# Will this change to a Trainium2 kernel pass its check?

The kernel runs 3 model parts in a row (gemma, jetmoe, whisper) on the 8 cores of one Trainium2 chip. It is written with Tile and Bass and kept as a source tree under src/, which a build step joins into one file. The check builds it, runs it in the instruction-level simulator with the race detector on, and compares the outputs with a reference. The source before the change passes.

## The change

~~~diff
--- a/src/common/exchange.py
+++ b/src/common/exchange.py
@@ -71,14 +71,15 @@
         every = [piece for parity in range(2) for _, pieces in moves(parity) for piece in pieces]
         self._sent(lane, 16, [src for _, src in every])
         self.cc.wait_inc(arrived, 16, acquire=[dst for dst, _ in every])
-    def to_root(self, slot, src, landing):
-        arrived, _ = self._begin(False)
+    def to_root(self, parts):
+        arrivals = [self._begin(False)[0] for _ in parts]
         for core in arms(self.tc, [POOL]):
-            if core.rank:
-                how = dict(dma_engine_mask=core.engines_to(0), **core.target(0))
-                self.cc.remote_dma(slot(core.rank), src, remote_sem=arrived, local_sem=None, **how)
-            else:
-                self.cc.wait_inc(arrived, increments_to_root(), acquire=landing)
+            for arrived, (slot, src, landing) in zip(arrivals, parts):
+                if core.rank:
+                    how = dict(dma_engine_mask=core.engines_to(0), **core.target(0))
+                    self.cc.remote_dma(slot(core.rank), src, remote_sem=arrived, local_sem=None, **how)
+                else:
+                    self.cc.wait_inc(arrived, increments_to_root(), acquire=landing)
         self._sent()
     def _settle_oldest(self):
         lane = self.unread[0][0]
--- a/src/common/norms.py
+++ b/src/common/norms.py
@@ -1,5 +1,4 @@
-from src.common.hw import ACT, AF, ALU, AX, P
-from src.common.products import product, take
+from src.common.hw import AF, ALU, AX
 def square_sum(nc, values, total, junk, root=None):
     how = {} if root is None else dict(scale=root)
     return nc.scalar.activation(out=junk, in_=values, func=AF.Square, accum_out=total, **how)
@@ -12,18 +11,6 @@
         accum_out=scratch[:, 0:1],
     )
     power(nc, out, scratch[:, 0:1], minus_half)
-def share_row(k, column, row, rows, exchange):
-    ps = k.psum("row", [1, P])
-    product(k.nc, ps[:], column, k.c.ident32[:])
-    written = take(k.nc, ACT, row, ps[:])
-    exchange.gather_rows(rows, row)
-    return written
-def rsqrt_of_rows(k, use, rows, eight, out, eps):
-    ps = k.psum(use, [P, 1])
-    product(k.nc, ps[:], rows[eight, :], k.c.ones32[eight, 0:1])
-    k.nc.vector.tensor_scalar_add(out[:, 0:1], ps[:], eps)
-    power(k.nc, out[:, 1:2], out[:, 0:1], k.c.minus_half[:])
-    return out[:, 1:2]
 def rsqrt_by_root(nc, out, squares, width, eps, scratch):
     nc.scalar.activation(out=scratch, in_=squares, func=AF.Sqrt, scale=1.0 / width, bias=eps)
     nc.vector.reciprocal(out, scratch)
--- a/src/gemma/body.py
+++ b/src/gemma/body.py
@@ -21,7 +21,7 @@
     transpose_x(k, t, (0, 1), DVE)
     transpose_x(k, t, (2,), ACT)
 def load_up(k):
-    load_first_group(k, "w_up", k.last_row)
+    load_first_group(k, "w_up", k.last_mean)
 def load_second_group(k):
     load_gate_up(k, 1, k.last_x1T)
 STAGES = dict(
@@ -31,7 +31,7 @@
 def tokens(k, **stages):
     return {f"{name}{t}": stage(k, t) for name, stage in stages.items() for t in range(NT)}
 def prologue(k):
-    received = [*k.k_raw, *k.v, *k.mixT, *k.rows.values(), *k.h_main, *k.h_rest]
+    received = [*k.k_raw, *k.v, *k.mixT, *k.shares.values(), *k.h_main, *k.h_rest]
     k.ex = open_exchange(k, received, 24, 6, "a")
     load_attention(k)
     load_first_group(k, "w_gate", None)
@@ -59,15 +59,15 @@
     make_gains(k)
     steps = tokens(k, o=output_projection) | {"a3": k.a3}
     order = """
-        warm:7:4 a3 o0 a3* o0* o1 share:0:y load_up o1* o2 share:1:y o2* warm:5:5 residual:0 o3 share:2:y input:0
-        o3* residual:1 share:3:y warm:6:5 share:0:x input:1 warm:4:5 residual:2 share:1:x
+        warm:7:4 a3 o0 a3* o0* share:0:y load_up o1 o1* share:1:y o2 o2* share:2:y residual:0 o3 o3* share:3:y
+        input:0 share:0:x warm:4:5 residual:1 input:1 share:1:x warm:4:5 residual:2 input:2 share:2:x
     """
     play(k, order, STAGES, steps)
 def first_units(k):
     k.hidden_tiles()
     steps = tokens(k, s=mlp_scale) | {f"u{t}": gate_up(k, 0, t, t) for t in range(NT)}
     order = """
-        u0 share:2:x input:2 u0 residual:3 u0 s0 share:3:x input:3 load_second u1 s0* u0* u1 s1 u1 s1* u1* u2 u2 u2 s2
+        u0 residual:3 input:3 share:3:x load_second u0 u0 s0 u1 s0* u0* u1 s1 u1 s1* u1* u2 u2 u2 s2
     """
     play(k, order, STAGES, steps)
     load_gate_up(k, 2, None)
--- a/src/gemma/layer.py
+++ b/src/gemma/layer.py
@@ -65,8 +65,9 @@
             setattr(self, name, tile("mid", name, [P, NT], F32))
     def mlp_tiles(self):
         tile = self.tile
-        self.row = {n: tile("mid", f"row_{n}", [P, P], F32) for n in "yx"}
-        self.rows = {n: tile("mid", f"rows_{n}", [P, P], F32) for n in "yx"}
+        each = [(n, t) for n in "yx" for t in range(NT)]
+        self.shares = {(n, t): tile("mid", f"shares_{n}{t}", [P, N_CORES, 1], F32) for n, t in each}
+        self.added = {(n, t): tile("mid", f"added_{n}{t}", [P, N_CORES + 1], F32) for n, t in each}
         self.r = [tile("late", f"r{t}", [P, 9], F32) for t in range(NT)]
         self.x1 = tile("late", "x1", [P, NT, COLS])
         self.x1T = [(tile("mid", f"x1T{t}", [P, 2, P]), tile("mid", f"x1r{t}", [16, 2, P])) for t in range(NT)]
--- a/src/gemma/oproj.py
+++ b/src/gemma/oproj.py
@@ -1,5 +1,5 @@
 from src.common.hw import ALU, BF16, DVE, P
-from src.common.norms import rsqrt_of_rows, share_row, square_sum
+from src.common.norms import rsqrt_of_parts, square_sum
 from src.common.products import accumulate, combine, scaled_sum, take_blocks, take_scaled, transpose_all
 from src.common.vectors import TokenRow, feature_blocks, one_plus, spread
 from src.gemma.config import COLS, EPS, ROOT_D
@@ -11,21 +11,22 @@
     at = 6 + "yx".index(n)
     return k.r[t][:, at : at + 1]
 def share(k, t, n):
-    at = 32 * t
-    k.last_row = share_row(k, mine(k, t, n), k.row[n][at : at + 1, :], k.rows[n][at : at + 8, :], k.ex)
+    k.ex.gather(k.shares[n, t][:], mine(k, t, n))
 def mean_share(k, values, total):
-    square_sum(k.nc, values, total, k.junk[:, 0 : values.shape[1]], ROOT_D)
+    return square_sum(k.nc, values, total, k.junk[:, 0 : values.shape[1]], ROOT_D)
 def output_projection(k, t):
     y = k.psum("y", [P, COLS], turn=t)
     pairs = [(k.mixT[t][:, i // 2, i % 2, :], k.wo[:, i, :]) for i in range(16)]
     accumulate(k.nc, y[:], pairs[:8], stop=False)
     yield
     accumulate(k.nc, y[:], pairs[8:], start=False)
-    mean_share(k, y[:], mine(k, t, "y"))
+    k.last_mean = mean_share(k, y[:], mine(k, t, "y"))
     combine(k.nc, k.yg[t][:], y[:], k.g_a2[:], ALU.mult)
 def scale(k, t, n):
-    at = 2 * "yx".index(n)
-    return rsqrt_of_rows(k, "sum_" + n, k.rows[n], slice(32 * t, 32 * t + 8), k.r[t][:, at : at + 2], EPS)
+    at = "yx".index(n)
+    r = k.r[t][:, at : at + 1]
+    rsqrt_of_parts(k.nc, r, k.shares[n, t][:, :, 0], EPS, k.added[n, t][:], k.c.minus_half[:])
+    return r
 def residual(k, t):
     r = scale(k, t, "y")
     scaled_sum(k.nc, k.x1[:, t, :], k.yg[t][:], r, k.xs[:, t, :])
--- a/src/gemma/plan.py
+++ b/src/gemma/plan.py
@@ -25,7 +25,7 @@
 )
 BANKS = dict(
     xT=(0, 1, 6), rot=7, k=2, v=3, q=(4, 5), scores=6, pT=1, mix=7,
-    gain_a=7, row=1, y=(2, 3), sum_y=0, sum_x=6, x1T=0, r2=6,
+    gain_a=7, y=(2, 3), x1T=0, r2=6,
     gate=(4, 2), up=(5, 3),
     gate_pipe=(0, 2, 4), up_pipe=(1, 3, 5),
     y2=(0, 1, 2, 3, 4, 5), sum_y2=7,
--- a/src/jetmoe/combine.py
+++ b/src/jetmoe/combine.py
@@ -1,6 +1,7 @@
 from src.common.exchange import hand_over
-from src.common.hw import P, SP, ts
+from src.common.hw import P, POOL, SP, ts
 from src.common.products import accumulate, take
+from src.common.sync import look_back
 from src.common.topology import arms
 from src.jetmoe.config import GROUPS, IN_SBUF, OWN, TB, batch_columns, in_batch
 from src.jetmoe.plan import SUM_BANKS
@@ -24,13 +25,15 @@
         accumulate(k.nc, ob, pairs, start=False, skip_group_check=True)
     for cols, ob, which in sum_places(k, g):
         take(k.nc, which, k.near[i][0:OWN, 0, cols], ob)
-def collect(k, i):
-    near, far = k.near[i], k.far[i]
-    def slot(rank):
-        if rank < IN_SBUF[i]:
-            return near[ts(rank % 2, OWN), rank // 2, :]
-        return far[ts(rank - IN_SBUF[i], OWN), :]
-    k.ex_root.to_root(slot, near[0:OWN, 0, :], [near[:]] + ([far[:, :]] if far is not None else []))
+def collect(k):
+    def part(i, near, far):
+        def slot(rank):
+            if rank < IN_SBUF[i]:
+                return near[ts(rank % 2, OWN), rank // 2, :]
+            return far[ts(rank - IN_SBUF[i], OWN), :]
+        return slot, near[0:OWN, 0, :], [near[:]] + ([far[:, :]] if far is not None else [])
+    look_back(k.nc, k.following, on=POOL)
+    k.ex_root.to_root([part(i, *both) for i, both in enumerate(zip(k.near, k.far))])
 def hand_on(k, i):
     cols, width = batch_columns(i), k.following.shape[1]
     if cols.start < width:
--- a/src/jetmoe/overflow.py
+++ b/src/jetmoe/overflow.py
@@ -29,7 +29,7 @@
 def overflow_flag(k, ps):
     product(k.nc, ps[0:1, 80:81], k.over[:], k.groups[0:N, N_CORES:N])
     k.flag = k.small("flag", [1, 1], I32)
-    k.nc.vector.tensor_scalar(k.flag[:], ps[0:1, 80:81], 1.0, None, ALU.add)
+    k.nc.vector.tensor_copy(k.flag[:], ps[0:1, 80:81])
 def recompute_dense(k):
     nc = k.nc
     k.x_all = nc.dram_tensor("dense_x", [N_CORES * T, k.x_rows.shape[1]], BF16)
--- a/src/schedule.py
+++ b/src/schedule.py
@@ -47,7 +47,7 @@
         gemma.map.close()
         moe.map.let_go()
         moe.free(*(region for region in moe.map.regions if region not in ("near", "next")))
-        whisper_body.token_path(text, lambda i: collect(moe, i), lambda: store_moe(moe))
+        whisper_body.token_path(text, lambda: collect(moe), lambda: store_moe(moe))
 def feed(moe, slots, pieces=None):
     moe.slots(*slots)
     moe.ring.feed(f"ring{slots[0]}", pieces or slots)
--- a/src/whisper/body.py
+++ b/src/whisper/body.py
@@ -25,8 +25,6 @@
 def first_residual(k):
     k.res1 = residual(k, k.xb, 4, 0, "x1")
     o_projection(k, lambda: play_units(k, "K21 T30"), lambda: play_units(k, "T31"))
-def collect_rows(k, batch):
-    k.collect(batch)
 def second_residual(k):
     k.res2 = residual(k, k.x1f, 5, 2, "x2", more=6)
 def load_middle(k, n):
@@ -38,7 +36,7 @@
     swap_c=swap_c, project=project_qkv, take_v=evacuate_v, turn=self_transposes, turn_c=self_transposes_c,
     scores=self_scores, softmax=self_softmax, turn_p=self_mix_transpose, mix=self_mix, gather_O=gather_mixO,
     gather_C=gather_mixC, residual1=first_residual, residual2=second_residual, load_middle=load_middle,
-    settle=settle_units, collect=collect_rows, fold_cq=fold_cq, spread_cq=spread_cq, cross_q=cross_q, swap_cq=swap_cq, swap_k=swap_k,
+    settle=settle_units, fold_cq=fold_cq, spread_cq=spread_cq, cross_q=cross_q, swap_cq=swap_cq, swap_k=swap_k,
     q_tiles=cross_q_tiles, qc_tile=cross_qc_tile, swap_v=swap_v, cross_scores=cross_scores,
     cross_softmax=cross_softmax, norm=cross_norm, turn_cross=cross_transpose, spread_norm=cross_spread,
 )
@@ -69,14 +67,14 @@
     more_constants(k)
     evacuate_qk(k)
     order = """
-        swap_c collect:0 project:2 turn T00 T01 scores:0 scores:1 take_v k_bias K00a K01a warm:2:0 softmax:0 softmax:1
+        swap_c project:2 turn T00 T01 scores:0 scores:1 take_v k_bias K00a K01a warm:2:0 softmax:0 softmax:1
         turn_p:0:1 warm:1:0 mix:0:1 gather_O K00b turn_c T10 scores:2 T11 softmax:2 K01b T20 turn_p:2 warm:1:4
-        mix:2 gather_C collect:1
+        mix:2 gather_C
     """
     play_units(k, order)
 def keys(k):
     order = """
-        row_tables late_constants K10 K11 T21 load_middle:0 M0 own K20 residual1 collect:2 norms K30 load_middle:1
+        row_tables late_constants K10 K11 T21 load_middle:0 M0 own K20 residual1 norms K30 load_middle:1
         T40 K31 fold_cq
     """
     play_units(k, order)
@@ -124,7 +122,7 @@
     k.registers()
     mask(k)
     connect(k)
-    k.collect = collect
+    collect()
     k.vn = k.tile("w_out", "vn", [128, NF, 320])
     k.late = late_weights(k)
     self_attention(k)
--- a/src/whisper/mlp.py
+++ b/src/whisper/mlp.py
@@ -100,7 +100,7 @@
 def gather_output(k, seen):
     own = take(k.nc, DVE, k.OUT[:, 0, :], k.yc[:])
     no_wait(k.tc, own, k.mark["cleared"], "ordered through rstd")
-    k.ex.to_root(lambda rank: k.OUT[:, rank, :], k.yc[:], [k.OUT[:]])
+    k.ex.to_root([(lambda rank: k.OUT[:, rank, :], k.yc[:], [k.OUT[:]])])
     for tile in seen:
         look_back(k.nc, tile)
     look_back(k.nc, *k.mem, *k.w_ck, *k.w_qkv, k.w_oO, k.w_oC, k.rowsB, k.rowsO, k.b_cv, k.b_cq, k.b_up)
~~~

## Review

The diff removes share_row, rsqrt_of_rows, k.last_row and collect:i, and calls rsqrt_of_parts, to_root with a list and gather on k.shares. Which lines of src/ define or still use these names, and is the flag of recompute_dense compared with a value that depended on the removed add of 1.0?

~~~text
$ grep -rnE 'rsqrt_of_parts|share_row|rsqrt_of_rows|last_row|last_mean|to_root|gather_rows|def gather|\.gather\(|k\.collect|\bcollect\b|k\.rows\b|k\.flag|increments_to_root|let_go|following' src
src/jetmoe/dispatch.py:26:def gathered(k):
src/jetmoe/dispatch.py:30:def gather_tile(k, b):
src/jetmoe/body.py:25:def gathered_blocks(k, first, end):
src/jetmoe/body.py:45:def connect(k, following):
src/jetmoe/body.py:46:    k.received_tiles(following)
src/jetmoe/body.py:47:    remote = [k.hs_all, k.s_recv, *k.y_recv, k.following]
src/jetmoe/body.py:111:    flag = k.nc.values_load(k.flag[:], min_val=0, max_val=N_CORES * E + E)
src/jetmoe/layer.py:28:    def received_tiles(self, following):
src/jetmoe/layer.py:30:        self.following = self.tile("next", "next_x", following)
src/jetmoe/overflow.py:31:    k.flag = k.small("flag", [1, 1], I32)
src/jetmoe/overflow.py:32:    k.nc.vector.tensor_scalar(k.flag[:], ps[0:1, 80:81], 1.0, None, ALU.add)
src/jetmoe/overflow.py:120:    x = k.tile("dense", "dense_next", k.following.shape, F32)
src/jetmoe/overflow.py:122:    k.nc.vector.tensor_copy(k.following[:], x[:])
src/jetmoe/combine.py:27:def collect(k, i):
src/jetmoe/combine.py:33:    k.ex_root.to_root(slot, near[0:OWN, 0, :], [near[:]] + ([far[:, :]] if far is not None else []))
src/jetmoe/combine.py:35:    cols, width = batch_columns(i), k.following.shape[1]
src/jetmoe/combine.py:38:        hand_over(k.ex, k.following, k.near[i][0:OWN:TB, 0, 0:n], slice(cols.start, cols.start + n))
src/whisper/cross_attn.py:70:def gather_cmix(k):
src/whisper/cross_attn.py:71:    k.ex.gather(k.CO[:], k.cmixO[:])
src/whisper/cross_attn.py:72:    k.ex.gather(k.CM[:], k.cmixC[:])
src/whisper/body.py:29:    k.collect(batch)
src/whisper/body.py:41:    settle=settle_units, collect=collect_rows, fold_cq=fold_cq, spread_cq=spread_cq, cross_q=cross_q, swap_cq=swap_cq, swap_k=swap_k,
src/whisper/body.py:72:        swap_c collect:0 project:2 turn T00 T01 scores:0 scores:1 take_v k_bias K00a K01a warm:2:0 softmax:0 softmax:1
src/whisper/body.py:74:        mix:2 gather_C collect:1
src/whisper/body.py:79:        row_tables late_constants K10 K11 T21 load_middle:0 M0 own K20 residual1 collect:2 norms K30 load_middle:1
src/whisper/body.py:123:def token_path(k, collect, store):
src/whisper/body.py:127:    k.collect = collect
src/whisper/mlp.py:100:def gather_output(k, seen):
src/whisper/mlp.py:103:    k.ex.to_root(lambda rank: k.OUT[:, rank, :], k.yc[:], [k.OUT[:]])
src/whisper/columns.py:49:    k.ex.gather(ST[:], st[:])
src/whisper/columns.py:55:def gather_x(k, half, dst):
src/whisper/self_attn.py:87:def gather_mixO(k):
src/whisper/self_attn.py:88:    k.ex.gather(k.MO[:], k.mixO[:])
src/whisper/self_attn.py:89:def gather_mixC(k):
src/schedule.py:8:from src.jetmoe.combine import collect, store as store_moe
src/schedule.py:44:    text = Whisper(program, program.outs[2], moe.following[0:TEXT_TOKENS, :])
src/schedule.py:48:        moe.map.let_go()
src/schedule.py:50:        whisper_body.token_path(text, lambda i: collect(moe, i), lambda: store_moe(moe))
src/gemma/body.py:24:    load_first_group(k, "w_up", k.last_row)
src/gemma/body.py:34:    received = [*k.k_raw, *k.v, *k.mixT, *k.rows.values(), *k.h_main, *k.h_rest]
(59 lines in all)
~~~

The flag is loaded at src/jetmoe/body.py:111 from k.flag; the print stops at 40 of 59 lines, so it did not show where rsqrt_of_parts or gather are defined, a question left open. The hunk of to_root lies in exchange.py: how do _begin and _sent pick the arrival semaphore, for one part and for several?

~~~text
$ cat -n src/common/exchange.py | sed -n '1,80p'
1	from concourse.kernels.custom_comms import collective
2	from src.common.hw import ALL, ALU, N_CORES, POOL
3	from src.common.topology import arms, increments_to_root
4	RING = 34
5	def open_exchange(k, outs, sends, lanes, stream, patient=True):
6	    program = k.program
7	    n = sends + lanes if program.exchanges else RING
8	    assert sends + lanes <= RING
9	    program.exchanges += 1
10	    block = k.tc.collective(replica_groups=ALL, shared_outs=[o[:] for o in outs], sems=n, stream=stream)
11	    return Exchange(k.tc, block, n - sends - lanes, sends, patient)
12	class Exchange:
13	    def __init__(self, tc, block, spare, sends, patient):
14	        self.tc, self.block, self.patient = tc, block, patient
15	        self.cc = block.__enter__()
16	        slots = list(self.cc.sems)[spare:]
17	        self.arrivals, self.lanes = slots[:sends], slots[sends:]
18	        self.unread = []
19	    def _begin(self, tracked):
20	        lane = None
21	        if tracked:
22	            lane = self.lanes.pop(0)
23	            self.lanes.append(lane)
24	            while self.patient and any(u[0] is lane for u in self.unread):
25	                self._settle_oldest()
26	        return self.arrivals.pop(0), lane
27	    def _sent(self, lane=None, count=0, srcs=()):
28	        if lane is not None:
29	            self.unread.append((lane, count, list(srcs)))
30	        if self.block is not None:
31	            self.block.__exit__(None, None, None)
32	            self.block = None
33	    def meet(self, *outs):
34	        self.cc.wait_entry_barrier(synchronizes=[o[:] for o in outs])
35	        self._sent()
36	    def everyone(self, dst, src, repeat=None, tracked=True, later=False, **pattern):
37	        arrived, lane = self._begin(tracked)
38	        if repeat is not None:
39	            pattern["repeat"] = repeat
40	        inc = self.cc.remote_dma_broadcast_einops(dst, src, remote_sem=arrived, local_sem=lane, **pattern)
41	        self._sent(lane, self.tc.nc.gpsimd.remote_dma_broadcast_local_sem_inc, [src])
42	        if later:
43	            return arrived, inc, dst
44	        self.arrive((arrived, inc, dst))
45	    def gather(self, dst, src):
46	        self.everyone(dst, src, _pattern("R p -> S p R", src))
47	    def gather_rows(self, dst, src):
48	        self.everyone(dst, src, _pattern("R p -> S (R p)", src))
49	    def scatter(self, dst, src, **how):
50	        return self.everyone(dst, src, rearrange=_pattern("R (S i) -> S i R", src), **how)
51	    def scatter_rows(self, dst, src, **how):
52	        sizes = dict(i=src.shape[0] // N_CORES)
53	        return self.everyone(dst, src, rearrange=_pattern("R (S i) -> S (R i)", src), sizes=sizes, **how)
54	    def scatter_blocks(self, dst, src, **how):
55	        i, blocks = src.shape[0] // N_CORES, src.rearrange("p (c f) -> p c f", c=N_CORES)
56	        return self.everyone(dst, blocks, rearrange="R (S i) c f -> S (c i) R f", sizes=dict(i=i), **how)
57	    def arrive(self, arrival):
58	        slot, inc, dst = arrival
59	        self.cc.wait_inc(slot, inc, acquire=[dst])
60	    def pair(self, moves):
61	        arrived, lane = self._begin(True)
62	        share = 16 // len(moves(0))
63	        for core in arms(self.tc, [POOL]):
64	            self.cc.remote_dma_fused(
65	                [
66	                    core.transfer(core.rank ^ flip, range(n * share, (n + 1) * share), pieces, arrived)
67	                    for n, (flip, pieces) in enumerate(moves(core.rank % 2))
68	                ],
69	                local_sem=lane,
70	            )
71	        every = [piece for parity in range(2) for _, pieces in moves(parity) for piece in pieces]
72	        self._sent(lane, 16, [src for _, src in every])
73	        self.cc.wait_inc(arrived, 16, acquire=[dst for dst, _ in every])
74	    def to_root(self, slot, src, landing):
75	        arrived, _ = self._begin(False)
76	        for core in arms(self.tc, [POOL]):
77	            if core.rank:
78	                how = dict(dma_engine_mask=core.engines_to(0), **core.target(0))
79	                self.cc.remote_dma(slot(core.rank), src, remote_sem=arrived, local_sem=None, **how)
80	            else:
~~~

The earlier print named src/jetmoe/body.py:111, where k.flag is read with values_load, and lines 45 to 47, where connect lists the remote tiles. What branch follows the load of k.flag, and which value of the flag selects it?

~~~text
$ cat -n src/jetmoe/body.py | sed -n '40,119p'
40	    )
41	    play(k, order[step], STAGES)
42	def last_tile(k):
43	    take_tile(k, TB - 1)
44	    play(k, f"norms:{TB - 1}:{TB} prepare_scales scales gathered:{ND - 1}:{ND}", STAGES)
45	def connect(k, following):
46	    k.received_tiles(following)
47	    remote = [k.hs_all, k.s_recv, *k.y_recv, k.following]
48	    k.ex = open_exchange(k, remote, SENDS, 7, "a", patient=False)
49	def shared_expert(k):
50	    order = f"""
51	        products:3 turn:0 gathered:0:4 turn:1 load_slots gathered:4:8 turn:2 gathered:8:{BLOCKS_BEFORE}
52	    """
53	    play(k, order, STAGES)
54	def gate_section(k, p):
55	    nc = k.nc
56	    with section(k.tc, "gate") as done:
57	        k.shape_reg = nc.tensor.shape_register(0)
58	        nc.tensor.move_shape([k.shape_reg], [[(1, k.n_slots)]])
59	        shared_activate(k, TB - 1, p)
60	        evacuate_gathered(k, range(BLOCKS_BEFORE, ND - 1), signal=p.blocks)
61	        gate_projection(k, p)
62	        activate_gate(k, p)
63	        used = [k.hsT, k.hs_last, k.sg_last, k.rstd, k.c.ident, k.sg, k.hT, k.gT, k.slot_rstd, *k.bank]
64	        done(p.tile3, 4, *used, *k.ring.read())
65	def up_start_section(k, p):
66	    with section(k.tc, "up_start") as done:
67	        p.up = Projection(k, p, 1)
68	        up_projection_start(k, p)
69	        done(p.started, 1, k.hT, *k.bank, *k.ring.read())
70	def up_section(k, p):
71	    with section(k.tc, "up") as done:
72	        up_projection_rest(k, p)
73	        take_shared_rows(k, p)
74	        multiply_up(k, p)
75	        done(p.sent, TB, k.s_send, k.hs_all, k.wsd)
76	        done(p.summed, TB, k.hid, k.c.zeros, *k.bank, *k.ring.read())
77	        done(p.upped, N_BANKS, k.sg, k.hT)
78	def down_section(k, p):
79	    with section(k.tc, "down") as done:
80	        for i, groups in enumerate(BATCHES):
81	            done(p.rows[groups[-1]], 2, k.y_send[i])
82	        done(p.rows[N_GROUPS - 1], 2, k.yw, k.c.ident, k.hid, *k.bank)
83	        for n, i in enumerate(k.ring.last_pieces()):
84	            done(p.spent, n + 1, k.ring.slots[i % k.ring.n])
85	        p.down = Reader(k.ring, k.nc.tensor, p, 2 * N_PIECES, len(DOWN), P, spent=p.spent)
86	        down_pieces(k, p, range(0, COMPLETE[0] + 2))
87	        turn_windows(k, p, 0)
88	        down_pieces(k, p, range(COMPLETE[0] + 2, COMPLETE[1] + 3))
89	        turn_windows(k, p, 1)
90	        down_pieces(k, p, range(COMPLETE[1] + 3, len(DOWN)))
91	        turn_windows(k, p, 2)
92	        turn_windows(k, p, 3)
93	        for which in (DVE, ACT):
94	            for groups in ((0,), (1,), (2, 3)):
95	                for g in groups:
96	                    cut_windows(k, p, g, which)
97	                for g in groups:
98	                    copy_rows(k, p, g, which)
99	        k.nc.gpsimd.wait_ge(k.ring.freed, SEND_BEHIND)
100	def routed_expert(k):
101	    p = k.p
102	    gate_section(k, p)
103	    hidden = shared_gather_send(k)
104	    load_window_starts(k)
105	    up_start_section(k, p)
106	    for arrival in hidden:
107	        k.ex.arrive(arrival)
108	    up_section(k, p)
109	    k.free("hs_all")
110	def overflow_check(k):
111	    flag = k.nc.values_load(k.flag[:], min_val=0, max_val=N_CORES * E + E)
112	    with k.tc.If(flag > 0):
113	        recompute_dense(k)
114	def down_and_sums(k, between):
115	    down_section(k, k.p)
116	    k.free(*(f"slot{i}" for i in range(k.ring.n)))
117	    k.finished_tiles()
118	    between()
119	    shared_rows_exchange(k)
~~~

exchange.py line 26 gives each transfer a fresh arrivals entry and lines 30-32 close the block at its first _sent; src/jetmoe/body.py lines 111-113 run recompute_dense when the flag exceeds 0. The diff drops the add of 1.0 in overflow_flag. What values does k.over hold in overflow.py, and does recompute_dense run on both versions?

~~~text
$ cat -n src/jetmoe/overflow.py | sed -n '1,70p'
1	import concourse.bass as bass
2	from src.common.exchange import gather_over_cores, sum_over_cores
3	from src.common.hw import AF, ALU, AX, BF16, F32, I32, N_CORES, P, SP, ts
4	from src.common.norms import rsqrt_by_root, square_sum
5	from src.common.products import accumulate, combine, product
6	from src.common.vectors import feature_blocks
7	from src.jetmoe.combine import own_terms
8	from src.jetmoe.config import CAP, D, E, EPS, ND, NF, OWN, ROWS, T, TB, WIN, batch_columns
9	N = N_CORES + 1
10	CHUNK = 256
11	def overflow_limits(k):
12	    pool = k.nc.gpsimd
13	    k.groups = k.small("groups", [P, N])
14	    pool.tensor_tensor(k.groups[:, 0:N_CORES], k.before[:, 1:N], k.before[:, 0:N_CORES], ALU.subtract)
15	    pool.memset(k.groups[:, N_CORES:N], 1.0)
16	    part = k.small("limit_i", [N, 1], I32)
17	    pool.iota(part[:], pattern=[[1, 1]], base=0, channel_multiplier=1)
18	    k.limit = k.small("limit", [N, 1], F32)
19	    pool.tensor_scalar(k.limit[:], part[:], float(N_CORES), float(CAP - WIN), ALU.is_equal, ALU.mult)
20	    pool.tensor_scalar(k.limit[:], k.limit[:], float(WIN), None, ALU.add)
21	def overflow_products(k, ps):
22	    product(k.nc, ps[0:N, 64 : 64 + E], k.groups[:], k.total[:])
23	def overflow_counts(k, ps):
24	    over = k.small("over", [N, E + 1], F32)
25	    k.nc.vector.tensor_scalar(over[:, 0:E], ps[0:N, 64 : 64 + E], k.limit[:], None, ALU.is_gt)
26	    k.nc.vector.tensor_reduce(over[:, E : E + 1], over[:, 0:E], AX, ALU.add)
27	    k.over = k.small("over16", [N, 1])
28	    k.nc.vector.tensor_copy(k.over[:], over[:, E : E + 1])
29	def overflow_flag(k, ps):
30	    product(k.nc, ps[0:1, 80:81], k.over[:], k.groups[0:N, N_CORES:N])
31	    k.flag = k.small("flag", [1, 1], I32)
32	    k.nc.vector.tensor_scalar(k.flag[:], ps[0:1, 80:81], 1.0, None, ALU.add)
33	def recompute_dense(k):
34	    nc = k.nc
35	    k.x_all = nc.dram_tensor("dense_x", [N_CORES * T, k.x_rows.shape[1]], BF16)
36	    gather_over_cores(k.tc, k.x_rows, k.x_all)
37	    part = nc.dram_tensor("dense_part", [T, D], F32)
38	    total = nc.dram_tensor("dense_total", [T, D], F32)
39	    scratch = dense_tiles(k)
40	    with k.tc.For_i(0, T, P) as t0:
41	        weight = normalize(k, scratch, t0)
42	        with k.tc.For_i(0, NF, 1) as f:
43	            hidden_block(k, scratch, f)
44	        with k.tc.For_i(0, D, CHUNK) as c0:
45	            down_chunk(k, scratch, c0, weight, part[bass.ds(t0, P), bass.ds(c0, CHUNK)])
46	    k.free("dense", "dense_w")
47	    add_owned(k, part)
48	    sum_over_cores(k.tc, part, total)
49	    replace_rows(k, total)
50	def dense_tiles(k):
51	    def tile(name, shape, dtype=BF16, region="dense"):
52	        return k.tile(region, "dense_" + name, shape, dtype)
53	    flat = k.yw[:].rearrange("p a u s r -> p (a u s r)")
54	    return dict(
55	        x=flat, sg=k.sg[:].rearrange("p f s -> p (f s)"),
56	        h=tile("h", [P, D])[:], w=[tile(f"w{m}", [P, ND, P], region="dense_w") for m in range(2)],
57	        wd=tile("wd", [P, NF, CHUNK]),
58	        gates=tile("gates", [P, E]), mine=tile("mine", [P, E], F32),
59	        **{name: tile(name, [P, 1], F32)[:] for name in ("weight", "ssq", "eps", "std", "rstd")},
60	    )
61	def normalize(k, s, t0):
62	    nc, dve, dma = k.nc, k.nc.vector, k.nc.sync.dma_start
63	    width = k.x_all.shape[1]
64	    for r in range(N_CORES):
65	        rows = s["x"][ts(r, ROWS), 0 : N_CORES * width].rearrange("i (c f) -> i c f", f=width)
66	        dma(out=rows, in_=k.x_all[bass.ds(t0 + r * T, P), :].rearrange("(c i) f -> i c f", i=ROWS))
67	    x = s["x"][:, 0:D]
68	    dma(out=s["gates"][:], in_=k.ins["gates"][bass.ds(t0, P), :])
69	    combine(nc, s["mine"][:], s["gates"][:], k.is_mine[:], ALU.mult)
70	    dve.tensor_reduce(s["weight"], s["mine"][:], AX, ALU.add)
~~~

overflow.py lines 25 to 32 give a count of overflows plus 1.0, so before the change flag > 0 is met on each run; after it, likely only on a real overflow. Lines 1-70 did not show what dense code rewrites. Now the Gemma hunks: the scales move from columns 1 and 3 of k.r to 0 and 1. Which lines read k.r by column or call scale, and where are rsqrt_of_parts and ex_root defined?

~~~text
$ grep -rnE '\.r\[|rsqrt_of_parts|ex_root|overflow_check|\.near\b|\.far\b|scale\(k, t|"near"|last_mean|load_first_group|last_x1T|def gather_x|r2\b' src
src/jetmoe/dispatch.py:14:        out=k.ssq[:, tiles], in0=k.ssq[:, tiles], scalar1=1.0 / D, scalar2=EPS, op0=ALU.mult, op1=ALU.add
src/jetmoe/body.py:110:def overflow_check(k):
src/jetmoe/body.py:121:    k.ex_root = open_exchange(k, k.finished, len(BATCHES), 0, "c")
src/jetmoe/body.py:129:    k.ex_root.meet(*k.finished)
src/jetmoe/body.py:131:    overflow_check(k)
src/jetmoe/layer.py:40:        self.near, self.far = [], []
src/jetmoe/layer.py:43:            self.near.append(self.tile("near", f"near{i}", [P, in_sbuf // 2, n]))
src/jetmoe/layer.py:44:            self.far.append(self.nc.dram_tensor(f"far{i}", [rows, n], BF16) if rows else None)
src/jetmoe/layer.py:45:        self.finished = [*self.near, *(far[:, :] for far in self.far if far is not None)]
src/jetmoe/overflow.py:118:    for i, near in enumerate(k.near):
src/jetmoe/combine.py:26:        take(k.nc, which, k.near[i][0:OWN, 0, cols], ob)
src/jetmoe/combine.py:28:    near, far = k.near[i], k.far[i]
src/jetmoe/combine.py:33:    k.ex_root.to_root(slot, near[0:OWN, 0, :], [near[:]] + ([far[:, :]] if far is not None else []))
src/jetmoe/combine.py:38:        hand_over(k.ex, k.following, k.near[i][0:OWN:TB, 0, 0:n], slice(cols.start, cols.start + n))
src/jetmoe/combine.py:41:        for i, (near, far) in enumerate(zip(k.near, k.far)) if core.rank == 0 else ():
src/whisper/layer.py:13:        self.qkc_in, self.cqc = tile("near", "qkc_in", [T, 2, 32]), tile("near", "cqc", [T, 64])
src/whisper/layer.py:16:        self.kx, self.kcr = tile("near", "kx", [P, HF]), tile("near", "kcr", [P, HF])
src/whisper/layer.py:17:        self.vr, self.vo = tile("far", "vr", [P, NF, 192]), tile("near", "vo", [P, NF, 128])
src/whisper/layer.py:18:        self.CO, self.CM = tile("near", "CO", [P, N_CORES, T]), tile("far", "CM", [64, N_CORES, TC])
src/whisper/layer.py:19:        self.ST1, self.ST2 = (tile("near", n, [T, N_CORES, 2], F32) for n in ("ST1", "ST2"))
src/whisper/columns.py:55:def gather_x(k, half, dst):
src/whisper/loads.py:52:    k.stream.section("ld_whisper2", k.next_loads, after=k.mark["x"], in_flight=lambda i: IN_FLIGHT)
src/schedule.py:49:        moe.free(*(region for region in moe.map.regions if region not in ("near", "next")))
src/gemma/down.py:26:    nc, r, got, pair = k.nc, k.r[t], k.got[t], k.pair
src/gemma/body.py:10:    load_attention, load_columns, load_down, load_first_group, load_gate_up, load_owned_gain,
src/gemma/body.py:24:    load_first_group(k, "w_up", k.last_row)
src/gemma/body.py:26:    load_gate_up(k, 1, k.last_x1T)
src/gemma/body.py:37:    load_first_group(k, "w_gate", None)
src/gemma/layer.py:73:        self.r2 = tile("mid", "r2", [P, NT, P], F32)
src/gemma/mlp.py:13:    r2 = k.r2[:, t : t + 1, :].to_broadcast([P, 3, P])
src/gemma/mlp.py:15:        lambda: combine(nc, b["gate"][:], ps["gate"][:], r2, ALU.mult),
src/gemma/mlp.py:17:        lambda: combine(nc, b["up"][:], ps["up"][:], r2, ALU.mult),
src/gemma/mlp.py:37:        done(dve, 2, ps["up"], k.r2)
src/gemma/plan.py:28:    gain_a=7, row=1, y=(2, 3), sum_y=0, sum_x=6, x1T=0, r2=6,
src/gemma/loads.py:35:def load_first_group(k, name, after):
src/gemma/oproj.py:12:    return k.r[t][:, at : at + 1]
src/gemma/oproj.py:26:def scale(k, t, n):
src/gemma/oproj.py:28:    return rsqrt_of_rows(k, "sum_" + n, k.rows[n], slice(32 * t, 32 * t + 8), k.r[t][:, at : at + 2], EPS)
src/gemma/oproj.py:30:    r = scale(k, t, "y")
src/gemma/oproj.py:43:        k.last_x1T = take_scaled(nc, DVE, b[:, j, :], ps[0:16, 2 + j, :], k.gr[:, j : j + 1])
(52 lines in all)
~~~

src/gemma/down.py:26 takes k.r[t] whole as r; the print is cut at 40 of 52 lines and shows no definition of rsqrt_of_parts, still open, while ex_root opens at src/jetmoe/body.py:121 with meet at 129. Which columns of r does down.py read or write around line 26, and could they clash with columns 0, 1, 6 and 7 used by the changed oproj.py?

~~~text
$ cat -n src/gemma/down.py | sed -n '1,62p'
1	from src.common.exchange import hand_over_blocks
2	from src.common.hw import ACT, ALU, DVE, P, SP, ts
3	from src.common.norms import power
4	from src.common.order import run
5	from src.common.products import accumulate, combine, product, scaled_sum, take
6	from src.common.topology import arms
7	from src.common.vectors import one_plus
8	from src.gemma.config import CHUNKS, COLS, D, EPS, FC, NT, OWN
9	TAKES = (DVE, ACT, DVE, ACT, ACT)
10	def send_x1(k):
11	    k.ex_out.scatter_rows(k.x1_own[:], k.x1[:])
12	def make_gain(k):
13	    k.g_m2 = one_plus(k, "late", "g_m2", k.g_m2_raw[:], [P, COLS])
14	def down(k, t, beside):
15	    part = k.parts[t % 2]
16	    if t >= 2:
17	        k.ex_out.release(part)
18	    for c, (lo, hi) in enumerate(CHUNKS):
19	        y = k.psum("y2", [P, hi - lo], turn=len(CHUNKS) * t + c)
20	        accumulate(k.nc, y[:], [(k.hid[t, n // 3][:, n % 3, :], k.w_down[n][:, lo:hi]) for n in range(FC // P)])
21	        take(k.nc, TAKES[c], part[:, lo:hi], y[:])
22	        for end in beside.get(c, ()):
23	            run(end, 1)
24	    k.ex_out.scatter_blocks(k.got[t][:], part[:])
25	def finish(k, t):
26	    nc, r, got, pair = k.nc, k.r[t], k.got[t], k.pair
27	    combine(nc, got[:, 0:4, :], got[:, 0:4, :], got[:, 4:8, :], ALU.add)
28	    combine(nc, pair[:], got[:, 0:2, :], got[:, 2:4, :], ALU.add)
29	    combine(nc, k.y2[:], pair[:, 0, :], pair[:, 1, :], ALU.add)
30	    nc.vector.tensor_tensor_reduce(
31	        out=k.rows_out[t][:], in0=k.y2[:], in1=k.y2[:], scale=1.0 / D, scalar=0.0, op0=ALU.mult, op1=ALU.add,
32	        accum_out=r[:, 8:9],
33	    )
34	    combine(nc, k.y2[:], k.y2[:], k.g_m2[:], ALU.mult)
35	    yield
36	    if k.spare is None:
37	        ps, how = k.psum("sum_y2", [P, 1])[:], {}
38	    else:
39	        ps, how = k.spare[:, t : t + 1], dict(start=False, skip_group_check=True)
40	    product(nc, ps, k.same[:].rearrange("p c i -> p (c i)"), r[:, 8:9], **how)
41	    nc.vector.tensor_scalar_add(r[:, 4:5], ps, EPS)
42	    power(nc, r[:, 5:6], r[:, 4:5], k.c.minus_half[:])
43	    scaled_sum(nc, k.rows_out[t][:], k.y2[:], r[:, 5:6], k.x1_own[:, t, :])
44	    hand_over_blocks(k.ex_out, k.next[t][:], k.rows_out[t][:])
45	    k.stream.store((k.own_rows[ts(t, P), :], k.rows_out[t][:]))
46	def store(k, t):
47	    for core in arms(k.tc, [SP]):
48	        if core.rank == 0:
49	            k.stream.store((k.out[ts(t, P), :], k.next[t][:]))
50	def keep_own(k):
51	    k.nc.vector.memset(k.own[:], 0.0)
52	    for t in range(NT):
53	        rows = k.own[32 * t : 32 * t + OWN, :].rearrange("i (c f) -> i c f", f=COLS)
54	        k.stream.store((rows, k.own_rows[ts(t, P), :].rearrange("(c i) f -> i c f", i=OWN)))
~~~

down.py lines 32 and 40 to 43 use columns 4, 5 and 8 of r, so no clash with 0, 1, 6 and 7 there. The next hazard is the order of the root exchange: src/jetmoe/body.py:121 opens it and 129 meets before overflow_check at 131. What stands between the opening, the meet and the flag branch?

~~~text
$ cat -n src/jetmoe/body.py | sed -n '108,136p'
108	    up_section(k, p)
109	    k.free("hs_all")
110	def overflow_check(k):
111	    flag = k.nc.values_load(k.flag[:], min_val=0, max_val=N_CORES * E + E)
112	    with k.tc.If(flag > 0):
113	        recompute_dense(k)
114	def down_and_sums(k, between):
115	    down_section(k, k.p)
116	    k.free(*(f"slot{i}" for i in range(k.ring.n)))
117	    k.finished_tiles()
118	    between()
119	    shared_rows_exchange(k)
120	    rows = [send_rows(k, i) for i in range(len(BATCHES))]
121	    k.ex_root = open_exchange(k, k.finished, len(BATCHES), 0, "c")
122	    for i, groups in enumerate(BATCHES):
123	        for g in groups:
124	            start_sums(k, g)
125	        k.ex.arrive(rows[i])
126	        for g in groups:
127	            finish_sums(k, g)
128	        hand_on(k, i)
129	    k.ex_root.meet(*k.finished)
130	    k.ex.settle()
131	    overflow_check(k)
~~~

Lines 121 to 131 show ex_root opened with len(BATCHES) sends and no lanes, met at 129, then overflow_check; what dense code ordered for next_x was not shown. The diff moves every collect ahead of self_attention in src/whisper/body.py. Which whisper stages stand near that point?

~~~text
$ cat -n src/whisper/body.py | sed -n '44,123p'
44	)
45	def first_stages(k):
46	    first_loads(k)
47	    first_vectors(k)
48	    small_loads(k)
49	    k.bg = kv_units(k)
50	def connect(k):
51	    received = k.received_tiles()
52	    k.ex = open_exchange(k, received, SENDS, 1, "b", patient=False)
53	    k.seen = [t for t in received if t is not k.OUT]
54	def self_attention(k):
55	    k.nc.scalar.preload_act_table_set("natural_log_exp_and_others")
56	    k.lnA, out = feature_columns(k, "tokens", k.rowsA, "lnA", "lnA", F32, NK)
57	    ln1_normalize(k)
58	    out()
59	    next_loads(k)
60	    keep_warm(k, 5, 4)
61	    ln1_transpose(k)
62	    keep_warm(k, 4, 4)
63	    constants(k)
64	    qkv_bias(k)
65	    out = residual_columns(k)
66	    project_qkv(k, 0)
67	    project_qkv(k, 1)
68	    out()
69	    more_constants(k)
70	    evacuate_qk(k)
71	    order = """
72	        swap_c collect:0 project:2 turn T00 T01 scores:0 scores:1 take_v k_bias K00a K01a warm:2:0 softmax:0 softmax:1
73	        turn_p:0:1 warm:1:0 mix:0:1 gather_O K00b turn_c T10 scores:2 T11 softmax:2 K01b T20 turn_p:2 warm:1:4
74	        mix:2 gather_C collect:1
75	    """
76	    play_units(k, order)
77	def keys(k):
78	    order = """
79	        row_tables late_constants K10 K11 T21 load_middle:0 M0 own K20 residual1 collect:2 norms K30 load_middle:1
80	        T40 K31 fold_cq
81	    """
82	    play_units(k, order)
83	    k.bg.loads += k.late
84	    order = """
85	        T41 M2 spread_cq K40 swap_k:0:4 T50 T51 K41 cross_q K50- K51- M4- v_bias- swap_cq q_tiles settle swap_k:4:6
86	    """
87	    play_units(k, order)
88	    k.kv_banks[:] = KV_BANKS[1]
89	    second_residual(k)
90	def values(k):
91	    k.bg.rate = 2
92	    order = """
93	        V00 V01 V10 V11 settle swap_v:0:2 cross_scores:0 qc_tile cross_softmax:0
94	        V20 V21 settle swap_v:2:3 cross_scores:1 cross_softmax:1
95	    """
96	    play_units(k, order)
97	    k.nc.scalar.preload_act_table_set("gelu_apprx_tanh_and_others")
98	    order = """
99	        V30 V31 settle swap_v:3:4 V40- V41- settle swap_v:4:5 norm:0 V50- V51- settle swap_v:5:6
100	        turn_cross:0:0 turn_cross:1:0 turn_cross:0:1 turn_cross:1:1 warm:1:6
101	    """
102	    play_units(k, order)
103	    cross_mix(k, [(g, f) for g in range(2) for f in range(4)] + [(0, 4), (1, 4)])
104	    play_units(k, "norm:1 spread_norm warm:1:6")
105	    cross_mix(k, [(0, 5), (1, 5)], last=True)
106	    cross_out(k)
107	    gather_cmix(k)
108	def mlp_and_output(k, store):
109	    keep_warm(k, 6, 6)
110	    fold_up(k, (0, 1, 2))
111	    co_projection(k, lambda: keep_warm(k, 2, 3))
112	    fold_up(k, (3, 4))
113	    k.stream.behind(k.bg.loads, k.mark["x2s"])
114	    store()
115	    final_residual(k)
116	    keep_warm(k, 4, 6)
117	    mlp(k)
118	    exchange_partials(k)
119	    k.ex.settle()
120	    keep_warm(k, 6, 5)
121	    reduce_columns(k)
122	    gather_output(k, k.seen)
123	def token_path(k, collect, store):
~~~

Lines 72 and 74 hold collect:0 and collect:1 in the order of self_attention before the change, while the diff calls collect() after connect and ahead of self_attention; readers of next_x and the Pool order were not shown there. The norms hunk keeps rsqrt_of_parts as likely the function above share_row. What do its parameters mean, and do the remaining functions still need the removed imports?

~~~text
$ cat -n src/common/norms.py | sed -n '1,40p'
1	from src.common.hw import ACT, AF, ALU, AX, P
2	from src.common.products import product, take
3	def square_sum(nc, values, total, junk, root=None):
4	    how = {} if root is None else dict(scale=root)
5	    return nc.scalar.activation(out=junk, in_=values, func=AF.Square, accum_out=total, **how)
6	def power(nc, out, values, minus_half):
7	    nc.gpsimd.tensor_tensor(out=out, in0=values, in1=minus_half, op=ALU.pow)
8	def rsqrt_of_parts(nc, out, parts, eps, scratch, minus_half):
9	    n = parts.shape[1]
10	    nc.vector.tensor_scalar(
11	        out=scratch[:, 1 : n + 1], in0=parts, scalar1=1.0, scalar2=eps, op0=ALU.mult, op1=ALU.add,
12	        accum_out=scratch[:, 0:1],
13	    )
14	    power(nc, out, scratch[:, 0:1], minus_half)
15	def share_row(k, column, row, rows, exchange):
16	    ps = k.psum("row", [1, P])
17	    product(k.nc, ps[:], column, k.c.ident32[:])
18	    written = take(k.nc, ACT, row, ps[:])
19	    exchange.gather_rows(rows, row)
20	    return written
21	def rsqrt_of_rows(k, use, rows, eight, out, eps):
22	    ps = k.psum(use, [P, 1])
23	    product(k.nc, ps[:], rows[eight, :], k.c.ones32[eight, 0:1])
24	    k.nc.vector.tensor_scalar_add(out[:, 0:1], ps[:], eps)
25	    power(k.nc, out[:, 1:2], out[:, 0:1], k.c.minus_half[:])
26	    return out[:, 1:2]
27	def rsqrt_by_root(nc, out, squares, width, eps, scratch):
28	    nc.scalar.activation(out=scratch, in_=squares, func=AF.Sqrt, scale=1.0 / width, bias=eps)
29	    nc.vector.reciprocal(out, scratch)
30	def rsqrt_by_exp(nc, out, variance, **eps):
31	    nc.scalar.activation(out=out, in_=variance, func=AF.Ln, scale=1.0, **eps)
32	    nc.scalar.activation(out=out, in_=out, func=AF.Exp, scale=-0.5)
33	def mean_and_variance(nc, values, out, stats, cuts):
34	    for n, (lo, hi) in enumerate(zip(cuts, cuts[1:])):
35	        last = nc.vector.bn_stats(out=stats[:, n, :], in_=values[:, lo:hi])
36	    nc.vector.bn_aggr(out=out, in_=stats)
37	    return last
38	def center_and_scale(nc, out, values, mean, rstd, parts=2):
39	    width = values.shape[1] // parts
40	    for lo in range(0, width * parts, width):
~~~

norms.py lines 10 to 14 sum the eight parts through accum_out on DVE and take the power on Pool (line 7); whether eps enters once was not shown. None of lines 1 to 40 uses a removed import outside the two removed functions. The diff adds look_back on Pool and k.last_mean as the after of load_first_group. Where does src/common define look_back, and what does it do with an after?

~~~text
$ grep -rnE '^def look_back|^def no_wait|^    (nc|engine|tc|inst|on|for|with|return|if|waits?)\b.*(on|nop|wait|dep|sync|tile)|def load_first_group|after=|after\b|def hand_over|def _pattern|wait_inc|look_back\(|remote_dma' src/common
src/common/sync.py:16:def section(tc, name, after=None):
src/common/sync.py:20:    with tc.tile_critical(name=name, done=listed) as inner:
src/common/sync.py:21:        if after is not None:
src/common/sync.py:22:            start_after(tc, inner, after)
src/common/sync.py:24:def start_after(tc, instruction, earlier, reason="(no reason given)"):
src/common/sync.py:26:    tc.add_manual_dep(instruction, earlier.ins.name, info, reason=reason)
src/common/sync.py:27:def no_wait(tc, later, earlier, reason):
src/common/sync.py:28:    tc.declare_no_dep(later.ins, earlier.ins, reason=reason)
src/common/sync.py:29:def look_back(nc, *spent, on=SP):
src/common/sync.py:33:    for n, (on, issue, sem) in enumerate(jobs):
src/common/products.py:26:    if scale is None:
src/common/stream.py:3:from src.common.sync import section, start_after
src/common/stream.py:9:    return Load([tile], [(tile[:] if dst is None else dst, src)])
src/common/stream.py:12:    return Load([tile], [(tile[:, cut], src[:, cut]) for cut in cuts])
src/common/stream.py:18:    def section(self, name, loads, after=None, in_flight=lambda i: SLOTS):
src/common/stream.py:20:        with section(self.tc, name, after) as done:
src/common/stream.py:31:    def behind(self, loads, after):
src/common/stream.py:35:                start_after(self.tc, start.ins, after, "keep bulk loads out of the exchange's way")
src/common/vectors.py:6:    return ap.rearrange("(p k) c -> p k c", p=P) if n is None else ap.rearrange("(p k) c -> p k c", k=n)
src/common/exchange.py:40:        inc = self.cc.remote_dma_broadcast_einops(dst, src, remote_sem=arrived, local_sem=lane, **pattern)
src/common/exchange.py:41:        self._sent(lane, self.tc.nc.gpsimd.remote_dma_broadcast_local_sem_inc, [src])
src/common/exchange.py:59:        self.cc.wait_inc(slot, inc, acquire=[dst])
src/common/exchange.py:64:            self.cc.remote_dma_fused(
src/common/exchange.py:73:        self.cc.wait_inc(arrived, 16, acquire=[dst for dst, _ in every])
src/common/exchange.py:79:                self.cc.remote_dma(slot(core.rank), src, remote_sem=arrived, local_sem=None, **how)
src/common/exchange.py:81:                self.cc.wait_inc(arrived, increments_to_root(), acquire=landing)
src/common/exchange.py:88:        self.cc.wait_inc(lane, sum(u[1] for u in mine), acquire_for_writing=srcs, block_collective=True)
src/common/exchange.py:98:def _pattern(rows, src):
src/common/exchange.py:105:def hand_over(exchange, x, rows, cols=slice(None)):
src/common/exchange.py:108:def hand_over_blocks(exchange, x, rows):
src/common/softmax.py:16:    nc.scalar.activation(
src/common/norms.py:5:    return nc.scalar.activation(out=junk, in_=values, func=AF.Square, accum_out=total, **how)
src/common/norms.py:28:    nc.scalar.activation(out=scratch, in_=squares, func=AF.Sqrt, scale=1.0 / width, bias=eps)
src/common/norms.py:31:    nc.scalar.activation(out=out, in_=variance, func=AF.Ln, scale=1.0, **eps)
src/common/norms.py:32:    nc.scalar.activation(out=out, in_=out, func=AF.Exp, scale=-0.5)
src/common/norms.py:48:    nc.vector.tensor_scalar(out=mean, in0=minus_mean, scalar1=-1.0, scalar2=None, op0=ALU.mult)
src/common/hw.py:24:    return {PE: nc.tensor, DVE: nc.vector, ACT: nc.scalar, POOL: nc.gpsimd, SP: nc.sync}[which]
~~~

The grep placed look_back at src/common/sync.py:29 and start_after at 24, which takes earlier.ins.name, so an ACT instruction such as k.last_mean likely fits; load_first_group and the body of hand_over were not shown. The diff calls look_back with k.following on POOL just before the root wait. What does it do on Pool?

~~~text
$ cat -n src/common/sync.py | sed -n '1,50p'
1	from contextlib import contextmanager
2	from concourse import mybir
3	from src.common.hw import SP, engine
4	class Semaphores:
5	    def __init__(self, tc):
6	        self.tc, self.held = tc, {}
7	    def get(self, name):
8	        if name not in self.held:
9	            self.held[name] = self.tc.alloc_semaphore(name)
10	        return self.held[name]
11	    def ring(self, name, n):
12	        return [self.get(f"{name}{i}") for i in range(n)]
13	    def engines(self, *names):
14	        return [self.get(f"by_{name}") for name in names]
15	@contextmanager
16	def section(tc, name, after=None):
17	    listed = {}
18	    def done(sem, value, *tiles):
19	        listed.setdefault((sem, value), []).extend(tile[:] for tile in tiles)
20	    with tc.tile_critical(name=name, done=listed) as inner:
21	        if after is not None:
22	            start_after(tc, inner, after)
23	        yield done
24	def start_after(tc, instruction, earlier, reason="(no reason given)"):
25	    info = mybir.DependencyInfo(mybir.DependencyClass.Sync, mybir.DependencyReason.DATA)
26	    tc.add_manual_dep(instruction, earlier.ins.name, info, reason=reason)
27	def no_wait(tc, later, earlier, reason):
28	    tc.declare_no_dep(later.ins, earlier.ins, reason=reason)
29	def look_back(nc, *spent, on=SP):
30	    waiter = engine(nc, on)
31	    waiter.keepalive_nop([waiter.lower_ap(tile[:]) for tile in spent])
32	def in_turn(completed, jobs, first=0):
33	    for n, (on, issue, sem) in enumerate(jobs):
34	        on.wait_ge(completed, first + n + 1)
35	        issue().then_inc(sem, 1)
36	class Signals:
37	    def __init__(self, sems, *names, **rings):
38	        self.owed = []
39	        for name in names:
40	            setattr(self, name, sems.get(name))
41	        for name, n in rings.items():
42	            setattr(self, name, sems.ring(name, n))
43	    def __call__(self, instruction, *sems):
44	        queue = [*self.owed, *sems]
45	        if queue:
46	            instruction.then_inc(queue[0], 1)
47	        self.owed = queue[1:]
~~~

sync.py lines 29 to 31 show look_back as a keepalive nop over the tile on the named engine, with no semaphore given; whether its wait covers readers was not shown. Two places to look for a lost order are waits waived by hand through no_wait (line 27) and a changed after (line 21). Which lines of src/ waive a wait, with what reason, and how does load_first_group use after?

~~~text
$ grep -rnE 'no_wait\(|declare_no_dep|start_after\(|\.section\(|def load_first_group|last_row\b|share_row|rsqrt_of_rows|rsqrt_of_parts|"row"|sum_[xy]\b|k\.rows?\[' src
src/jetmoe/dispatch.py:57:            no_wait(k.tc, done, square, "the slots' scales come from the squares already")
src/jetmoe/loads.py:17:    k.stream.section("moe_wsd", [load(k.wsd, runs(k.ins["w_sd"][:, :]))])
src/jetmoe/loads.py:24:    k.stream.section("moe_shared", [Load([k.ws], ws)])
src/whisper/mlp.py:102:    no_wait(k.tc, own, k.mark["cleared"], "ordered through rstd")
src/whisper/loads.py:24:    k.stream.section("small", [*loads, Load([k.rowsO, k.b_cv, k.b_cq, k.b_up], rest)])
src/whisper/loads.py:48:    k.stream.section("ld_whisper", [mem(0), *halves(k.w_ck, wck), *qkv[:2]])
src/whisper/loads.py:52:    k.stream.section("ld_whisper2", k.next_loads, after=k.mark["x"], in_flight=lambda i: IN_FLIGHT)
src/gemma/body.py:24:    load_first_group(k, "w_up", k.last_row)
src/gemma/plan.py:28:    gain_a=7, row=1, y=(2, 3), sum_y=0, sum_x=6, x1T=0, r2=6,
src/gemma/loads.py:29:    k.stream.section("ld", loads)
src/gemma/loads.py:34:    k.stream.section("ld_g_m2", [Load([k.g_m2_raw], blocks)])
src/gemma/loads.py:35:def load_first_group(k, name, after):
src/gemma/loads.py:36:    k.stream.section(f"ld_{name}", [main_rows(k, name, k.w_all[name, 0], slice(0, 384), 2)], after=after)
src/gemma/loads.py:48:    k.stream.section(f"ld_gu{g}", loads, after=after)
src/gemma/loads.py:50:    k.stream.section("ld_down", [load(w, k.ins["w_down"][ts(n, P), :]) for n, w in enumerate(k.w_down)])
src/gemma/oproj.py:2:from src.common.norms import rsqrt_of_rows, share_row, square_sum
src/gemma/oproj.py:15:    k.last_row = share_row(k, mine(k, t, n), k.row[n][at : at + 1, :], k.rows[n][at : at + 8, :], k.ex)
src/gemma/oproj.py:28:    return rsqrt_of_rows(k, "sum_" + n, k.rows[n], slice(32 * t, 32 * t + 8), k.r[t][:, at : at + 2], EPS)
src/common/sync.py:22:            start_after(tc, inner, after)
src/common/sync.py:24:def start_after(tc, instruction, earlier, reason="(no reason given)"):
src/common/sync.py:27:def no_wait(tc, later, earlier, reason):
src/common/sync.py:28:    tc.declare_no_dep(later.ins, earlier.ins, reason=reason)
src/common/stream.py:35:                start_after(self.tc, start.ins, after, "keep bulk loads out of the exchange's way")
src/common/norms.py:8:def rsqrt_of_parts(nc, out, parts, eps, scratch, minus_half):
src/common/norms.py:15:def share_row(k, column, row, rows, exchange):
src/common/norms.py:16:    ps = k.psum("row", [1, P])
src/common/norms.py:21:def rsqrt_of_rows(k, use, rows, eight, out, eps):
~~~

The grep showed two calls of no_wait in src/, at src/jetmoe/dispatch.py:57 and src/whisper/mlp.py:102, the second about the take of k.yc into k.OUT, two tiles in the to_root call that the diff rewrites, and src/gemma/loads.py:35-36 passing after to a section. Still open: whether look_back waits for readers, how eps enters accum_out, the body of hand_over, and the memory plan of region mid. Does the changed kernel pass the check?

## Verdict

1. The Gemma scales now come from gathered columns summed by rsqrt_of_parts, instead of rows summed on PE. The grep over src/ finds uses of share_row and rsqrt_of_rows in oproj.py, which the diff rewrites. Scales move to columns 0 and 1 of k.r; down.py:31-42 uses 4, 5 and 8, and mine uses 6 and 7, so no overlap is seen.
2. load_first_group formerly took an ACT take as after; k.last_mean is an ACT activation (norms.py:5), set before load_up in the new order. The section still carries it (loads.py:35-36).
3. power is on Pool (norms.py:7). In the new order each residual precedes the gather of its x share, so no cycle is seen there.
4. Each part of to_root takes its own arrival from exchange.py:26, and body.py:121 opens len(BATCHES) sends, so counts do not mix. ex_root has met at body.py:129. The root's wait_inc now stands ahead of self_attention; in to_root the other cores send and call no wait_inc, so a deadlock is unlikely.
5. The flag loses 1.0, so dense recomputation likely stops unless groups overflow. next_x and near then keep the sparse results. This weighs most: the sparse values were overwritten before; hand_over was not read.
6. Open: accumulation of eps, 4-byte gathers, the mid layout, and remote operations while block b is open; body.py:121-129 shows a like nesting, which proves nothing. Each is weighed as likely harmless.

Forecast: passes.

## The check

~~~text
tile_stack_gemma_jetmoe_whisper_b.py: 50 modules, 3134 lines
Relative error of output 0 in the simulator: 8.000e-03
Relative error of output 1 in the simulator: 9.048e-03
Relative error of output 2 in the simulator: 1.020e-02
1 passed
~~~

## What the pass rests on

The run passed with relative errors of 8.000e-03 to 1.020e-02, so the three outputs agree with the reference; the output shows neither whether the dense branch was taken nor what the look_back on k.following guards. The diff adds it just before to_root. Where does lib/concourse/tile.py define wait_inc and the acquire of a buffer?

~~~text
$ grep -rnE 'def wait_inc|def keepalive_nop|acquire_for_writing|block_collective|def remote_dma|def wait_entry_barrier' lib/concourse/tile.py
(library or docs, not printed)
~~~

The grep found wait_inc defined at line 727 of lib/concourse/tile.py. Which later instructions carry an announced arrival?

~~~text
$ cat -n lib/concourse/tile.py | sed -n '727,806p'
(library or docs, not printed)
~~~

In to_root, wait_inc names near, and far where there is one, in acquire. The parts of to_root each take their own slot in src/common/exchange.py. Which instructions of store in src/jetmoe/combine.py read the landing tiles on the root, and do they read one part at a time?

~~~text
$ cat -n src/jetmoe/combine.py | sed -n '26,64p'
26	    for cols, ob, which in sum_places(k, g):
27	        take(k.nc, which, k.near[i][0:OWN, 0, cols], ob)
28	def collect(k):
29	    def part(i, near, far):
30	        def slot(rank):
31	            if rank < IN_SBUF[i]:
32	                return near[ts(rank % 2, OWN), rank // 2, :]
33	            return far[ts(rank - IN_SBUF[i], OWN), :]
34	        return slot, near[0:OWN, 0, :], [near[:]] + ([far[:, :]] if far is not None else [])
35	    look_back(k.nc, k.following, on=POOL)
36	    k.ex_root.to_root([part(i, *both) for i, both in enumerate(zip(k.near, k.far))])
37	def hand_on(k, i):
38	    cols, width = batch_columns(i), k.following.shape[1]
39	    if cols.start < width:
40	        n = min(cols.stop, width) - cols.start
41	        hand_over(k.ex, k.following, k.near[i][0:OWN:TB, 0, 0:n], slice(cols.start, cols.start + n))
42	def store(k):
43	    for core in arms(k.tc, [SP]):
44	        for i, (near, far) in enumerate(zip(k.near, k.far)) if core.rank == 0 else ():
45	            out, first = k.out[:, batch_columns(i)].rearrange("(b q) f -> b q f", b=TB), IN_SBUF[i] * OWN // TB
46	            for b in range(TB):
47	                k.stream.store((out[b, 0:first].rearrange("(a q) f -> q a f", q=P // TB), near[b::TB]))
48	            if far is not None:
49	                k.stream.store((out[:, first:], far[:, :].rearrange("(q b) f -> b q f", b=TB)))
~~~

Lines 42 to 49 of combine.py store near and far from SP arms per part, after the join of the arms in to_root. The gathers of the diff have another open side: columns 6 and 7 of k.r are read by the sends while columns 0 and 1 are written. The library grep pointed to tile.py:952 and 971 on sources; what must hold before a source of a tracked send is written?

~~~text
$ cat -n lib/concourse/tile.py | sed -n '952,1000p'
(library or docs, not printed)
~~~

Lines 952 to 1000 show that the broadcast takes a local_sem and returns the increment of remote_sem; they state no wait on a written source without reduce, so that stays open. Does the kernel still pass when each scale is written into the column that the broadcast reads?

In src/gemma/oproj.py, mine places the sums that the gather broadcasts in columns 6 and 7 of k.r, and scale writes through power on Pool into columns 0 and 1. The separate columns guard the source of a broadcast whose local semaphore is not waited for until its lane is settled. The arrivals in k.shares show that the peers' parts have come, not that this core's send has been read for each peer. With one column for both, the power overwrites a source still being read, and the run should likely fail with a data race.

~~~diff
--- a/src/gemma/oproj.py
+++ b/src/gemma/oproj.py
@@ -8,7 +8,7 @@
     k.gm = one_plus(k, "mid", "gm", k.gm_raw[:], [P, 2])
     k.gr = one_plus(k, "mid", "gr", k.gr_raw[:], [16, 2])
 def mine(k, t, n):
-    at = 6 + "yx".index(n)
+    at = "yx".index(n)
     return k.r[t][:, at : at + 1]
 def share(k, t, n):
     k.ex.gather(k.shares[n, t][:], mine(k, t, n))
~~~

The build should succeed, and the run likely stops with a RaceCondition between the Pool power that writes column 0 of an r tile and the broadcast that still reads that column as its source.

~~~text
tile_stack_gemma_jetmoe_whisper_b.py: 50 modules, 3134 lines
E   concourse.bass_interp.WorkerRaceCondition: Worker process crashed during simulation: 2 (exit code 1), 4 (exit code 1), 5 (exit code 1), 7 (exit code 1)
E   Worker 2 raised bass_rust.RaceCondition: Single-core race (core 1)
E   WRITE(gemma_r0_194) without proper synchronization with prior op READ(gemma_r0_194) that updates collective_30_88 to 32, but this WRITE only waited on collective_30_88 >= 16. The prior op reads the source of core 1's remote-DMA group 9: 4 of 8 directions arrived; core 1 semaphore 137: arrival value 2, this WRITE is ordered after 16; core 3 semaphore 137: arrival value 16, this WRITE is ordered after 0; core 4 semaphore 137: arrival value 16, this WRITE is ordered after 0; core 6 semaphore 137: arrival value 16, this WRITE is ordered after 0 (semaphore values counted in increments since the start of the program).
E   Prior Instruction I-2042 :  PL RemoteDMABroadcastHostgenTriggerAnt wait:S[Activation_88]>=44 out=[dt.float32@gemma_shares_y0_178_set:[[8, 128], [1, 8]]] in=[dt.float32@gemma_r0_194_set:[[9, 128], [1, 1]]] contiguous_bytes=4 remote_sem=137 remote_sem_name=collective_12_88 local_sem_update=SyncUpdate(sync_type='semaphore', id=155, ant_name='collective_30_88', update_mode='sem-add-imm', update_value=16, update_reg=None) src_stride_d=0 src_stride_i=262144 src_stride_j=0 dst_stride_s=4 dst_stride_i=262144 dst_stride_j=0 dim_i=128 dim_j=1 dst_shared=False cce=0 cce_dtype=0 replica_group_size=8 port_peer_only=False  layer=timed_kernel
E   Current Instruction I-2107 :  PL TensorTensor wait:S[DVE_88]>=122 out=[dt.float32@gemma_r0_194_set:[[9, 128], [1, 1]]] in=[dt.float32@gemma_added_y0_186_set:[[9, 128], [1, 1]], dt.float32@shared_minus_half_367_set:[[1, 128], [1, 1]]] op=AluOpType.pow  update:S[Pool_88]++1 layer=timed_kernel
E   Prior READ AP: PhysicalAccessPattern(ap=[[9, 128], [1, 1]], offset=0, dtype=dt.float32, dynamic_ap_info=None, memref='gemma_r0_194', memsetref='gemma_r0_194_set', shape_register=None, bass_ap=None)
E   Current WRITE AP: PhysicalAccessPattern(ap=[[9, 128], [1, 1]], offset=0, dtype=dt.float32, dynamic_ap_info=None, memref='gemma_r0_194', memsetref='gemma_r0_194_set', shape_register=None, bass_ap=None)
E   Shadow view of prior READ:598
E   Shadow view of current WRITE:598
E   Prior Instruction Traceback:
E     File "test_sim_stack_gemma_jetmoe_whisper_b.py", line 1161, in test_tile_stack_gemma_jetmoe_whisper_b
E       _rtest()
E     File "test_sim_stack_gemma_jetmoe_whisper_b.py", line 867, in test_tile_stack_gemma_jetmoe_whisper_b
E       _ret = tile_stack_gemma_jetmoe_whisper_b_kernel(tc, ins, outs)
E     File "src/main.py:11, in tile_stack_gemma_jetmoe_whisper_b_kernel
E       schedule__schedule(common_program__Program(tc, ins, outs, sbuf, psum))
E     File "src/schedule.py:24, in schedule__schedule
E       gemma_body__projection_and_norm(gemma)
E     File "src/gemma/body.py:65, in gemma_body__projection_and_norm
E       common_order__play(k, order, gemma_body__STAGES, steps)
E     File "src/common/order.py:17, in common_order__play
E       stages[name](k, *(int(arg) if arg.isdigit() else arg for arg in args))
E     File "src/gemma/oproj.py:14, in gemma_oproj__share
E       k.ex.gather(k.shares[n, t][:], gemma_oproj__mine(k, t, n))
E     File "src/common/exchange.py:46, in gather
E       self.everyone(dst, src, common_exchange___pattern("R p -> S p R", src))
E     File "src/common/exchange.py:40, in everyone
E       inc = self.cc.remote_dma_broadcast_einops(dst, src, remote_sem=arrived, local_sem=lane, **pattern)
E     File "concourse/tile.py", line 989, in remote_dma_broadcast_einops
E     File "concourse/bass.py", line 830, in remote_dma_broadcast_einops
E   Current Instruction Traceback:
E     File "test_sim_stack_gemma_jetmoe_whisper_b.py", line 1161, in test_tile_stack_gemma_jetmoe_whisper_b
E       _rtest()
E     File "test_sim_stack_gemma_jetmoe_whisper_b.py", line 867, in test_tile_stack_gemma_jetmoe_whisper_b
E       _ret = tile_stack_gemma_jetmoe_whisper_b_kernel(tc, ins, outs)
E     File "src/main.py:11, in tile_stack_gemma_jetmoe_whisper_b_kernel
E       schedule__schedule(common_program__Program(tc, ins, outs, sbuf, psum))
E     File "src/schedule.py:24, in schedule__schedule
...
E     File "src/common/norms.py:6, in common_norms__power
E       nc.gpsimd.tensor_tensor(out=out, in0=values, in1=minus_half, op=common_hw__ALU.pow)
E   caused by RuntimeError: in instruction I-2107: OpDebugInfo(OpDebugInfoData { op_name: None, tensorizer_id: None, filename: Some("tile_stack_gemma_jetmoe_whisper_b.py"), lineno: Some(551), bass_funcname: Some("common_norms__power"), kernel_name: Some("test_tile_stack_gemma_jetmoe_whisper_b:timed_kernel"), 
E   (The other workers' errors are in this exception's `raised`, and on stderr.)
1 failed
~~~

## Why

In src/gemma/oproj.py the changed kernel broadcasts each sum from column 6 or 7 of a k.r tile, while power on Pool writes the scale into column 0 or 1. That version passed. With both in one column, the run failed with a RaceCondition on gemma_r0: power (I-2107) wrote the source of the share's broadcast (I-2042), whose read takes collective_30_88 to 32, while the write had waited only for 16. The runs bear out the separate columns, but do not isolate the root's earlier collection, the added look_back or the flag without its 1.0.

Pattern of these runs: the kernel held where the scale was written outside the bytes that the share's broadcast sends, and failed where it was written into them without an ordering behind that broadcast's read.

Read before the verdict: src/common/exchange.py:1-80, src/jetmoe/body.py:40-119, src/jetmoe/overflow.py:1-70, src/gemma/down.py:1-62, src/jetmoe/body.py:108-136, src/whisper/body.py:44-123, src/common/norms.py:1-40, src/common/sync.py:1-50.
